# Will this change to a Trainium2 kernel pass its check?

The kernel runs 3 model parts in a row (loftr, wavlm, wan) on the 8 cores of one Trainium2 chip. It is written with Tile and Bass and kept as a source tree under src/, which a build step joins into one file. The check builds it, runs it in the instruction-level simulator with the race detector on, and compares the outputs with a reference. The source before the change passes.

## The change

~~~diff
--- a/src/common/exchange.py
+++ b/src/common/exchange.py
@@ -5,8 +5,8 @@
         incs = [cc.remote_dma_broadcast_einops(dst, src, remote_sem=got, **how) for got, (dst, src) in zip(cc.sems, pairs)]
         for got, inc, (dst, _) in zip(cc.sems, incs, pairs):
             cc.wait_inc(got, inc, acquire=[dst])
-def gather(tc, *pairs, pattern=GATHER):
-    _sends(tc, pairs, repeat=pattern)
+def gather(tc, *pairs, pattern=GATHER, stream=None):
+    _sends(tc, pairs, stream=stream, repeat=pattern)
 def scatter(tc, *pairs, pattern=SCATTER):
     _sends(tc, pairs, rearrange=pattern)
 def quiet_gather(tc, dst, src, pattern, after):
--- a/src/common/norms.py
+++ b/src/common/norms.py
@@ -3,7 +3,7 @@
 ACT = mybir.ActivationFunctionType
 def over_tiles(ap, kt):
     return ap.unsqueeze(1).to_broadcast([ap.shape[0], kt, ap.shape[-1]])
-def center_and_scale(h, *, x, xb, ready, ones, banks, c, sq, rs, out, kt, n, eps):
+def center_and_scale(h, *, x, xb, ready, ones, banks, c, sq, rs, out, kt, n, eps, fill=lambda n: None, gaps=(3, 5)):
     nc, pe, act, dve = h.nc, h.pe, h.act, h.dve
     d = float(kt * 128)
     b0, b1 = (b[:, 0:n] for b in banks)
@@ -11,6 +11,7 @@
         ready(k)
         ins = nc.tensor.matmul(b0, lhsT=ones, rhs=xb[:, k, :], start=k == 0, stop=k == kt - 1)
     summed = pe.up(ins)
+    fill(gaps[0])
     dve.wait(pe, summed)
     centred = dve.up(nc.vector.scalar_tensor_tensor(c, over_tiles(b0, kt), -1.0 / d, x, ALU.mult, ALU.add))
     act.wait(dve, centred)
@@ -19,6 +20,7 @@
     for k in range(kt):
         ins = nc.tensor.matmul(b1, lhsT=ones, rhs=sq[:, k, :], start=k == 0, stop=k == kt - 1)
     act.wait(pe, pe.up(ins))
+    fill(gaps[1])
     scale = rsqrt(h, rs, b1, 1.0 / d, eps)
     dve.wait(act, scale)
     return dve.up(nc.vector.tensor_tensor(out, c, over_tiles(rs, kt), ALU.mult))
--- a/src/common/warm.py
+++ b/src/common/warm.py
@@ -3,4 +3,9 @@
     for _ in range(count):
         ins = h.nc.tensor.matmul(bank[:, :], lhsT=k["ident"][:, :], rhs=rhs, start=True, stop=True)
     return h.pe.up(ins)
+def filler(h, k, bank):
+    def fill(count):
+        if count:
+            warm(h, k, bank, count)
+    return fill
 
--- a/src/loftr/attend.py
+++ b/src/loftr/attend.py
@@ -1,20 +1,21 @@
 from concourse import mybir
-from src.loftr.config import HEADS, KT, N, NA, PAIRS
+from src.loftr.config import KT, N, NA
 ALU, ACT = mybir.AluOpType, mybir.ActivationFunctionType
 BF16 = mybir.dt.bfloat16
-def inside(h, k, t, q):
+def inside(h, k, t):
     nc, pe, dve = h.nc, h.pe, h.dve
-    pe.wait(dve, q)
     mask = k["causal"][:, :].unsqueeze(1).to_broadcast([N, 6, N])
     for part in range(2):
         bank = h.bank[4 + part]
-        for i in range(3):
-            p = part * 3 + i
-            ins = nc.tensor.matmul(
-                bank[0:N, i * 160 : (i + 1) * 160], lhsT=t["l_kT"][:, p, :], rhs=t["l_qbd"][:, p, :, :], start=True, stop=True
-            )
+        for i in range(6):
+            head = part * 6 + i
+            for name, cols in (("l_qa", slice(0, NA)), ("l_qb", slice(NA, N))):
+                ins = nc.tensor.matmul(
+                    bank[0:N, i * N + cols.start : i * N + cols.stop], lhsT=t["l_kT"][:, head // 2, :], rhs=t[name][:, head, cols],
+                    start=True, stop=True,
+                )
         dve.wait(pe, pe.up(ins))
-        out = t["l_sm"][:, part * 6 : part * 6 + 6, :]
+        out = t["l_sm"][:, part * 6 : part * 6 + 6, 0:N]
         have = dve.up(nc.vector.tensor_tensor(out, bank[0:N, 0:480].rearrange("p (a n) -> p a n", n=N), mask, ALU.mult))
     return have
 def before(h, k, t):
@@ -33,17 +34,11 @@
         bank = h.bank[2 + part]
         for i in range(6):
             head = part * 6 + i
-            pair, hh = divmod(head, 2)
             out = bank[:, i * 65 : (i + 1) * 65]
-            nc.tensor.matmul(out[0:N], lhsT=t["l_sm"][:, head, :], rhs=t["l_v1"][:, head, :], start=True, stop=False, skip_group_check=True)
-            nc.tensor.matmul(
-                out[0:NA], lhsT=t["l_qbd"][:, pair, hh, 0:NA], rhs=t["l_pab"][:, pair * 65 : pair * 65 + 65],
-                start=False, stop=False, skip_group_check=True,
-            )
-            ins = nc.tensor.matmul(
-                out[NA:N], lhsT=t["l_qbd"][:, pair, hh, NA:N], rhs=t["l_pab"][:, 390 + pair * 65 : 390 + pair * 65 + 65],
-                start=False, stop=True, skip_group_check=True,
-            )
+            pab = t["l_pab"][:, :].rearrange("p (b k e) -> p b k e", b=2, e=65)
+            nc.tensor.matmul(out, lhsT=t["l_sm"][:, head, :], rhs=t["l_v1"][:, head, :], start=True, stop=False)
+            nc.tensor.matmul(out, lhsT=t["l_qa"][:, head, :], rhs=pab[:, 0, head // 2, :], start=False, stop=False)
+            ins = nc.tensor.matmul(out, lhsT=t["l_qb"][:, head, :], rhs=pab[:, 1, head // 2, :], start=False, stop=True)
         dve.wait(pe, pe.up(ins))
         src = bank[0:N, 0:390].rearrange("p (a e) -> p a e", e=65)
         den = t["l_rs"][0:N, part * 6 : part * 6 + 6]
--- a/src/loftr/close.py
+++ b/src/loftr/close.py
@@ -1,5 +1,6 @@
 from concourse import mybir
 from src.common import matmul, norms
+from src.common.warm import filler
 from src.loftr.config import B_M, EPS, G_M, KT, N
 ALU, ACT = mybir.AluOpType, mybir.ActivationFunctionType
 BF16 = mybir.dt.bfloat16
@@ -12,12 +13,13 @@
     x1 = dve.up(nc.vector.tensor_tensor(t["l_x1"][:, :, :], h.bank[5][:, 0:480].rearrange("p (k n) -> p k n", n=N), t["l_xT"][:, :, :], ALU.add))
     act.wait(dve, x1)
     return x1, act.up(nc.scalar.copy(t["l_x1b"][:, :, :], t["l_x1"][:, :, :]))
-def second_norm(h, k, t, x1b):
+def second_norm(h, k, t, x1b, between):
     norms.center_and_scale(
         h, x=t["l_x1"][:, :, :], xb=t["l_x1b"], ready=lambda i: i or h.pe.wait(h.act, x1b), ones=k["ones"][:, :],
         banks=(h.bank[1], h.bank[2]), c=t["l_c"][:, :, :], sq=t["l_sq"][:, :, :], rs=t["l_rs"][:, :],
-        out=t["l_n"][:, :, :], kt=KT, n=N, eps=EPS,
+        out=t["l_n"][:, :, :], kt=KT, n=N, eps=EPS, fill=filler(h, k, h.bank[3]), gaps=(3, 0),
     )
+    between()
     return norms.gain_and_bias(h, x=t["l_n"], out=t["l_h"], gain=k["vecs"][:, G_M : G_M + KT], bias=k["vecs"][:, B_M : B_M + KT], kt=KT)
 def feed_forward(h, k, t, have):
     nc, pe, act, dve = h.nc, h.pe, h.act, h.dve
--- a/src/loftr/front.py
+++ b/src/loftr/front.py
@@ -55,10 +55,9 @@
     act.wait(dve, low)
     up = act.up(nc.scalar.activation(e[:, :], e[:, :], ACT.Exp))
     dve.wait(act, up)
-    for rows, out in outs:
-        shape = dict(n=N)
-        z = bank[rows, 0:480].rearrange("p (k n) -> p k n", **shape)
-        x = e[rows, :].rearrange("p (k n) -> p k n", **shape)
+    for rows, out, cols in outs:
+        z = bank[rows, 0:480].rearrange("p (k n) -> p k n", n=N)[:, :, cols]
+        x = e[rows, :].rearrange("p (k n) -> p k n", n=N)[:, :, cols]
         ins = nc.vector.scalar_tensor_tensor(out, z, 1.0, x, ALU.add, ALU.max)
     return dve.up(ins)
 def _weights(h, s, name):
@@ -75,7 +74,7 @@
     matmul.bias_cols(nc, h.bank[3][:, 0:480], t["l_bias"][0:6, 1, :], k["pick80"], 6, N)
     keys = pe.up(matmul.weight_cols(nc, h.bank[3], t["l_wk"], hT, range(KT), 6, N, wait=_weights(h, s, "k")))
     vals = pe.up(matmul.token_rows(nc, h.bank[4:6], hT, t["l_wv"], t["l_bv"], k["ones"], KT, N, 384, wait=_weights(h, s, "v")))
-    kT = feature_map(h, h.bank[3], keys, t["l_e1"], [(slice(0, 128), t["l_kT"][:, :, :])])
+    kT = feature_map(h, h.bank[3], keys, t["l_e1"], [(slice(0, 128), t["l_kT"][:, :, :], slice(0, N))])
     act.wait(pe, vals)
     for part in range(2):
         src = h.bank[4 + part][0:N, 0:384].rearrange("p (a b) -> p a b", b=64)
@@ -85,10 +84,12 @@
     nc, pe = h.nc, h.pe
     matmul.bias_cols(nc, h.bank[6][:, 0:480], t["l_bias"][0:6, 0, :], k["pick80"], 6, N)
     qs = pe.up(matmul.weight_cols(nc, h.bank[6], t["l_wq"], t["l_h"], range(KT), 6, N))
-    return feature_map(
-        h, h.bank[6], qs, t["l_e2"],
-        [(slice(0, 64), t["l_qbd"][0:64, :, 0, :]), (slice(64, 128), t["l_qbd"][64:128, :, 1, :])],
-    )
+    outs = []
+    for half in range(2):
+        rows = slice(half * 64, half * 64 + 64)
+        for name, cols in (("l_qa", slice(0, NA)), ("l_qb", slice(NA, N))):
+            outs.append((rows, t[name][rows, half : 12 : 2, cols], cols))
+    return feature_map(h, h.bank[6], qs, t["l_e2"], outs)
 def states(h, k, t, kT, v1):
     nc, pe, act, dve = h.nc, h.pe, h.act, h.dve
     pe.wait(dve, kT)
--- a/src/loftr/layer.py
+++ b/src/loftr/layer.py
@@ -2,12 +2,15 @@
 from src.common.warm import warm
 from src.common.lanes import GELU, LN_EXP
 from src.loftr import attend, close, front
+from src.wan import crosskv
 def _names(t, *names):
     return [t["l_" + n] for n in names]
 def opening(h, s, k, t, ins):
     nc = h.nc
     with h.section("loftr_front", [*s.ring, s.small, s.rows]):
-        nc.gpsimd.memset(t["l_qbd"][:, :, :, :], 0.0)
+        nc.gpsimd.memset(t["l_qa"][:, :, :], 0.0)
+        nc.gpsimd.memset(t["l_qb"][:, :, :], 0.0)
+        nc.gpsimd.memset(t["l_sm"][:, :, 80:128], 0.0)
         zeroed = h.pool.up(nc.gpsimd.memset(t["l_v1"][:, :, :], 1.0))
         front.loads(h, s, k, t, ins)
         h.table(LN_EXP)
@@ -33,30 +36,38 @@
         h.dve.holds(*_names(t, "xT", "c", "sq", "rs", "n", "h", "kT", "e1", "v1", "send"), *used)
         h.dve.holds(*(k[n] for n in ("ident", "ones", "vecs")))
         h.act.holds(*_names(t, "c", "sq", "e1", "v1", "knat", "send", "n", "h"), k["vecs"], *used)
-        h.pool.holds(t["l_qbd"], *(k[n] for n in ("flip", "swap", "causal", "pick80", "pick64", "earlier", "every", "percore", "cols", "table", "eye")))
+        h.pool.holds(*_names(t, "qa", "qb", "sm"), *(k[n] for n in ("flip", "swap", "causal", "pick80", "pick64", "earlier", "every", "percore", "cols", "table", "eye")))
+def queries(h, k, t):
+    with h.section("loftr_queries"):
+        front.queries(h, k, t)
+        warm(h, k, h.bank[3], 4)
+        h.pe.holds(*_names(t, "wq", "h", "bias"), k["ident"], k["pick80"], h.bank[6], h.bank[3])
+        h.act.holds(t["l_e2"])
+        h.dve.holds(*_names(t, "e2", "qa", "qb"), h.bank[6])
 def inside(h, k, t):
     with h.section("loftr_inside"):
-        attend.inside(h, k, t, front.queries(h, k, t))
-        vectors.turn(h, k["vecs"], t["l_vrows"], 12, 24, k["ident"], h.bank[7])
-        warm(h, k, h.bank[3], 4)
-        h.pe.holds(*_names(t, "kT", "qbd", "vrows", "wq", "h", "bias"), k["ident"], k["pick80"], *h.bank[3:8])
-        h.act.holds(t["l_e2"])
-        h.dve.holds(*_names(t, "sm", "e2", "qbd"), k["causal"], k["vecs"], *h.bank[4:8])
+        attend.inside(h, k, t)
+        vectors.turn(h, k["vecs"], t["l_vrows"], 12, 24, k["ident"], h.bank[6])
+        h.pe.holds(*_names(t, "kT", "qa", "qb", "vrows"), k["ident"], *h.bank[4:7])
+        h.dve.holds(t["l_sm"], k["causal"], k["vecs"], *h.bank[4:7])
 def prefix(h, k, t):
     with h.section("loftr_prefix"):
         attend.before(h, k, t)
-        warm(h, k, h.bank[7], 10)
-        h.pe.holds(t["l_got"], k["earlier"], k["every"], k["ident"], *h.bank[0:2], h.bank[7])
+        h.pe.holds(t["l_got"], k["earlier"], k["every"], *h.bank[0:2])
         h.act.holds(t["l_pre"], h.bank[0])
         h.dve.holds(t["l_pre"], h.bank[1])
-def closing(h, k, t):
+def closing(h, k, t, n):
     with h.section("loftr_close"):
+        counts = []
+        banks = [h.bank[3], h.bank[4]]
         mixed = attend.mix(h, k, t)
         x1, x1b = close.project(h, k, t, mixed)
-        have = close.second_norm(h, k, t, x1b)
+        have = close.second_norm(h, k, t, x1b, lambda: counts.extend(crosskv.project(h, k, n, banks)))
         h.table(GELU)
+        crosskv.store(h, n, banks, counts)
+        h.pe.holds(n["n_memT"], n["n_wckv"], n["n_bckv"], at=counts[1])
         y = close.feed_forward(h, k, t, have)
-        h.pe.holds(*_names(t, "sm", "v1", "qbd", "pab", "mix", "mixT", "x1b", "sq", "h", "hid", "wo", "wup", "wdown", "bias"), *h.bank)
+        h.pe.holds(*_names(t, "sm", "v1", "qa", "qb", "pab", "mix", "mixT", "x1b", "sq", "h", "hid", "wo", "wup", "wdown", "bias"), *h.bank)
         h.pe.holds(*(k[n] for n in ("ident", "ones", "pick80")))
         h.dve.holds(*_names(t, "rs", "mix", "x1", "xT", "c", "sq", "n", "h", "y"), k["vecs"], *h.bank)
         h.act.holds(*_names(t, "mixT", "x1", "x1b", "c", "sq", "hid", "n", "h"), k["vecs"], *h.bank)
--- a/src/loftr/plan.py
+++ b/src/loftr/plan.py
@@ -19,14 +19,15 @@
     ("l_kT", [128, 6, 80], BF16, "AC", 9472),
     ("l_e1", [128, 480], F32, "AC", 10432),
     ("l_e2", [128, 480], F32, "AC", 12352),
-    ("l_qbd", [128, 6, 2, 80], BF16, "AC", 14272),
+    ("l_qa", [128, 12, 128], BF16, "WM", 0),
+    ("l_qb", [128, 12, 128], BF16, "WM", 3072),
     ("l_v1", [80, 12, 65], BF16, "AC", 16192),
     ("l_knat", [80, 768], BF16, "AC", 17760),
     ("l_send", [128, 780], BF16, "AC", 19296),
     ("l_got", [128, 780], BF16, "AC", 26496),
     ("l_pre", [128, 780], BF16, "AC", 28064),
     ("l_pab", [128, 780], BF16, "AC", 29632),
-    ("l_sm", [80, 12, 80], BF16, "AC", 33344),
+    ("l_sm", [80, 12, 128], BF16, "WM", 6144),
     ("l_x1", [128, 6, 80], F32, "AC", 36864),
     ("l_mix", [80, 768], BF16, "AC", 10432),
     ("l_mixT", [128, 6, 80], BF16, "AC", 12352),
--- a/src/schedule.py
+++ b/src/schedule.py
@@ -37,23 +37,24 @@
         loftr_front.later_loads(s, l, ins, ("o",))
     wavlm.zeros(h, k, w)
     exchange.scatter(tc, (l["l_got"][:, :], l["l_send"][:, :]), pattern=exchange.ROWS)
-    loftr.inside(h, k, l)
-    wan.mem_columns(h, k, n)
+    loftr.queries(h, k, l)
     with h.section("small_wavlm", [s.late]):
         wavlm_loads.small_loads(h, s.late, nc.scalar, k, w, ins)
     loftr.prefix(h, k, l)
     exchange.scatter(tc, (l["l_pab"][:, :], l["l_pre"][:, :]), pattern=exchange.ROWS)
-    wan.cross_project(h, k, n)
+    loftr.inside(h, k, l)
+    wan.mem_columns(h, k, n)
     with h.section("small_wan", [s.late]):
         wan_loads.vector_rows(h, s.late, nc.scalar, k["rows2"], ins)
     with s.block(h, "stream_wavlm", gate=l["l_pab"]):
         loftr_front.later_loads(s, l, ins, ("mup", "mdown"))
-        wavlm_loads.loads(s, w, ins)
-        wan_loads.slot_columns(h, s, n, ins)
+        wavlm_loads.loads(s, w, ins, ("k", "v", "q"))
+    loftr.closing(h, k, l, n)
+    with s.block(h, "stream_wavlm_o"):
+        wavlm_loads.loads(s, w, ins, ("o",))
     exchange.quiet_gather(
         tc, n["n_kv2g"][:, :, :, :, :].rearrange("p t a r c -> p (t a) r c"), flat(n["n_kvs2"], "p t a c -> p (t a) c"),
         "R p j c -> S p j R c", l["l_pab"][:, :])
-    loftr.closing(h, k, l)
     wavlm.vector_table(h, k, w)
     wan.cond(h, k, n)
     wavlm.project(h, s, k, w, l["l_y"], l["l_y"][:, :, 0:NA])
@@ -69,39 +70,41 @@
         wan_loads.late_small(h, s.late, nc.sync, n, ins)
     exchange.gather(tc, *((flat(w[f"w_xg{c}"]), flat3(w[f"w_nb{c}"])) for c in range(2)))
     wan.modulation(h, k, n)
-    exchange.gather(tc, (n["n_modg"][:, :].rearrange("p (r c) -> p r c", r=8), n["n_msend"][:, :]))
+    exchange.gather(tc, (n["n_modg"][:, :].rearrange("p (r c) -> p r c", r=8), n["n_msend"][:, :]), stream="mod")
     exchange.quiet_gather(tc, y0_all[:, :, :], l["l_ynat"][:, :], "R p f -> S R p f", w["w_xg1"][:, :, :, :])
-    with s.block(h, "stream_cross", gate=w["w_xg1"]):
-        wan_loads.square(s, n, ins, "cq", range(0, 3))
+    with s.block(h, "stream_slots", gate=w["w_xg1"]):
+        wan_loads.slot_columns(h, s, n, ins)
+        wan_loads.square(s, n, ins, "cq", range(0, 1))
     wavlm.feed_forward(h, k, w)
     exchange.scatter(tc, *((flat(w[f"w_parts{c}"]), flat(w[f"w_part{c}"])) for c in range(2)))
     wan.spread(h, k, n)
     wan.fold(h, n, range(0, 6))
     wan.keep_warm(h, k, 8)
     with s.block(h, "stream_o", gate=w["w_parts1"]):
-        wan_loads.square(s, n, ins, "o", range(0, 3))
+        wan_loads.square(s, n, ins, "cq", range(1, 3))
     wavlm.finish(h, k, w)
     wan.input_norm(h, k, n, w)
     exchange.gather(tc, (flat(n["n_ng"]), flat3(n["n_wn"])))
     wan.rope_tables(h, k, n)
     with s.block(h, "stream_cq", gate=n["n_ng"]):
         wan_loads.square(s, n, ins, "cq", range(3, 4))
-        wan_loads.square(s, n, ins, "o", range(3, 4))
-        wan_loads.square(s, n, ins, "co", range(0, 1))
+        wan_loads.square(s, n, ins, "o", range(0, 1))
     wan.keep_warm(h, k, 8)
     wan.queries_keys(h, k, n)
     exchange.gather(tc, (n["n_sg"][:, :], n["n_srow"][:, :]), pattern="R p f -> S (R p) f")
     wan.values_rope(h, k, n)
     wan.keep_warm(h, k, 6, bank=5)
     with s.block(h, "stream_co", gate=n["n_sg"]):
-        wan_loads.square(s, n, ins, "co", range(1, 4))
+        wan_loads.square(s, n, ins, "o", range(1, 4))
+        wan_loads.square(s, n, ins, "co", range(0, 2))
     wan.self_attention(h, k, n)
     exchange.scatter(tc, (flat(n["n_recv"]), flat(n["n_send"])))
     wan.keep_warm(h, k, 10)
     wan.zeros(h, n)
     wavlm.rows_out(h, k, w)
     wan.token_stages(h, k, n, w)
-    with s.block(h, "stream_ffn"):
+    with s.block(h, "stream_ffn", gate=n["n_recv"]):
+        wan_loads.square(s, n, ins, "co", range(2, 4))
         wan_loads.feed_forward(s, n, ins)
     exchange.gather(tc, *((flat(n[f"n_hg{c}"]), flat3(n[f"n_h3{c}"])) for c in range(4)))
     exchange.quiet_gather(tc, y1_all[:, :, :], w["w_ynat"][:, :], "R p f -> S R p f", n["n_hg3"][:, :, :, :])
--- a/src/wan/crosskv.py
+++ b/src/wan/crosskv.py
@@ -19,16 +19,21 @@
         have = lane.up(copy(t["n_memT"][:, b * 4 : b * 4 + 4, :], view.rearrange("p (k r) -> p k r", r=256)))
         pe.wait(lane, have)
 def project(h, k, t, banks):
-    nc, pe, act, dve = h.nc, h.pe, h.act, h.dve
+    nc, pe = h.nc, h.pe
+    counts = []
     for tt, bank in enumerate(banks):
         out = bank[:, 0:384]
         nc.tensor.matmul(out, lhsT=k["ones"][0:1, :], rhs=t["n_bckv"][0:1, :], start=True, stop=False)
         for kk in range(12):
             ins = nc.tensor.matmul(out, lhsT=t["n_memT"][:, kk, tt * 128 : tt * 128 + 128], rhs=t["n_wckv"][:, kk, :], start=False, stop=kk == 11)
-        done = pe.up(ins)
+        counts.append(pe.up(ins))
+    return counts
+def store(h, t, banks, counts):
+    nc, act, dve = h.nc, h.act, h.dve
+    for tt, bank in enumerate(banks):
         lane, copy = (act, nc.scalar.copy) if tt else (dve, nc.vector.tensor_copy)
-        lane.wait(pe, done)
-        lane.up(copy(t["n_kvs2"][:, tt, :, :], out.rearrange("p (a c) -> p a c", a=2)))
+        lane.wait(h.pe, counts[tt])
+        lane.holds(t["n_kvs2"], at=lane.up(copy(t["n_kvs2"][:, tt, :, :], bank[:, 0:384].rearrange("p (a c) -> p a c", a=2))))
 def keys(h, k, t, banks):
     nc, pe, act, dve = h.nc, h.pe, h.act, h.dve
     vecs = k["vecs2"]
--- a/src/wan/layer.py
+++ b/src/wan/layer.py
@@ -26,12 +26,6 @@
         h.pe.holds(*_names(t, "mem", "memT"), k["ident"], *h.bank[0:3])
         h.act.holds(t["n_memT"], h.bank[1])
         h.dve.holds(t["n_memT"], h.bank[0], h.bank[2])
-def cross_project(h, k, t):
-    with h.section("wan_cross_project"):
-        crosskv.project(h, k, t, h.bank[3:5])
-        h.pe.holds(*_names(t, "memT", "wckv", "bckv"), k["ones"], *h.bank[3:5])
-        h.act.holds(t["n_kvs2"], h.bank[4])
-        h.dve.holds(t["n_kvs2"], h.bank[3])
 def cross_keys(h, k, t):
     with h.section("wan_keys"):
         crosskv.keys(h, k, t, h.bank[0:3])
--- a/src/wan/tokens.py
+++ b/src/wan/tokens.py
@@ -1,6 +1,7 @@
 import math
 from concourse import mybir
 from src.common import attend, matmul, norms
+from src.common.warm import filler
 from src.wan.config import D, EPS, GATE1, KT, N, SCALE, SCALE2, SHIFT2
 ALU, ACT = mybir.AluOpType, mybir.ActivationFunctionType
 def tiles(bank, n=N):
@@ -107,7 +108,7 @@
     norms.center_and_scale(
         h, x=t["n_x3"][:, :, :], xb=t["n_x3b"], ready=lambda i: i % 6 or h.pe.wait(h.act, x3b[i // 6]), ones=k["ones"][:, :],
         banks=(h.bank[6], h.bank[7]), c=t["n_c"][:, :, :], sq=t["n_sq"][:, :, :], rs=t["n_rs"][:, :],
-        out=t["n_n"][:, :, :], kt=KT, n=N, eps=EPS,
+        out=t["n_n"][:, :, :], kt=KT, n=N, eps=EPS, fill=filler(h, k, h.bank[5]), gaps=(5, 8),
     )
     return norms.gain_and_bias(
         h, x=t["n_n"], out=None, gain=t["n_mods"][:, SCALE2 : SCALE2 + 12], bias=t["n_mods"][:, SHIFT2 : SHIFT2 + 12], kt=KT,
--- a/src/wavlm/close.py
+++ b/src/wavlm/close.py
@@ -1,5 +1,6 @@
 from concourse import mybir
 from src.common import ffn, matmul, norms
+from src.common.warm import filler
 from src.wavlm.config import B_A, B_M, EPS, G_A, G_M, KT, N
 ALU = mybir.AluOpType
 BF16 = mybir.dt.bfloat16
@@ -7,7 +8,7 @@
     norms.center_and_scale(
         h, x=t[x][:, :, :], xb=t[xb], ready=lambda i: i or h.pe.wait(h.act, count), ones=k["ones"][:, :],
         banks=(h.bank[6], h.bank[7]), c=t["w_c"][:, :, :], sq=t["w_sq"][:, :, :], rs=t["w_rs"][:, :],
-        out=t["w_c"][:, :, :], kt=KT, n=N, eps=EPS,
+        out=t["w_c"][:, :, :], kt=KT, n=N, eps=EPS, fill=filler(h, k, h.bank[2]),
     )
     return norms.gain_and_bias(h, x=t["w_c"], out=t[out], gain=k["vecs2"][:, gain : gain + KT], bias=k["vecs2"][:, bias : bias + KT], kt=KT)
 def project(h, k, t, x):
--- a/src/wavlm/qkv.py
+++ b/src/wavlm/qkv.py
@@ -3,8 +3,8 @@
 from src.common.stream import weight_view
 from src.wavlm.config import KT, N
 ALU, ACT = mybir.AluOpType, mybir.ActivationFunctionType
-def loads(s, t, ins):
-    for name in ("k", "v", "q", "o"):
+def loads(s, t, ins, names):
+    for name in names:
         s.halves(("w", name), t["w_w" + name], ins["wavlm_w_" + name], parts=1)
 def ffn_loads(s, t, ins):
     for name in ("up", "down"):
~~~

## Review

The change places the new tiles l_qa and l_qb and the moved l_sm in an area named WM, moves weight loads between stream blocks, and adds filler matmuls. What order of sections, transfers and stream blocks does src/schedule.py give?

~~~text
$ cat -n src/schedule.py | sed -n '1,80p'
1	from src.common import consts, exchange
2	from src.common.arena import Arena, BF16
3	from src.common.lanes import Hands, Lane
4	from src.common.stream import Stream
5	from src.loftr import front as loftr_front
6	from src.loftr import layer as loftr
7	from src.loftr import plan as loftr_plan
8	from src.loftr.config import NA, NB
9	from src.wan import layer as wan
10	from src.wan import loads as wan_loads
11	from src.wan import plan as wan_plan
12	from src.wavlm import layer as wavlm
13	from src.wavlm import plan as wavlm_plan
14	from src.wavlm import qkv as wavlm_loads
15	def flat(t, pattern="p a b c -> p a (b c)"):
16	    return t[:, :, :, :].rearrange(pattern)
17	def flat3(t):
18	    return t[:, :, :].rearrange("p a b -> p (a b)")
19	def run(tc, ins, outs):
20	    nc = tc.nc
21	    arena = Arena(nc)
22	    h = Hands(tc)
23	    s = Stream(tc)
24	    s.small, s.rows, s.late, s.v = (Lane(tc, None, n) for n in ("small", "rows", "late", "v"))
25	    k = arena.plan(consts.ROWS)
26	    l, w, n = arena.plan(loftr_plan.ROWS), arena.plan(wavlm_plan.ROWS), arena.plan(wan_plan.ROWS)
27	    ins = {name: v[:] for name, v in ins.items()}
28	    ins["table"] = nc.inline_tensor(consts.table_data(), name="table_in")[:, :]
29	    ins["percore"] = nc.inline_tensor(consts.per_core_data().reshape(8 * 128, consts.PER_CORE), name="percore_in")[:, :]
30	    y0_all = nc.dram_tensor("y0_all", [8, 80, 768], BF16)
31	    y1_all = nc.dram_tensor("y1_all", [8, 64, 768], BF16)
32	    loftr.opening(h, s, k, l, ins)
33	    with s.block(h, "stream_loftr", small=s.late):
34	        wan_loads.mem_rows(s, n, ins)
35	        wan_loads.cross_columns(s, n, ins)
36	        wan_loads.bias_rows(s.late, nc.sync, n, ins)
37	        loftr_front.later_loads(s, l, ins, ("o",))
38	    wavlm.zeros(h, k, w)
39	    exchange.scatter(tc, (l["l_got"][:, :], l["l_send"][:, :]), pattern=exchange.ROWS)
40	    loftr.inside(h, k, l)
41	    wan.mem_columns(h, k, n)
42	    with h.section("small_wavlm", [s.late]):
43	        wavlm_loads.small_loads(h, s.late, nc.scalar, k, w, ins)
44	    loftr.prefix(h, k, l)
45	    exchange.scatter(tc, (l["l_pab"][:, :], l["l_pre"][:, :]), pattern=exchange.ROWS)
46	    wan.cross_project(h, k, n)
47	    with h.section("small_wan", [s.late]):
48	        wan_loads.vector_rows(h, s.late, nc.scalar, k["rows2"], ins)
49	    with s.block(h, "stream_wavlm", gate=l["l_pab"]):
50	        loftr_front.later_loads(s, l, ins, ("mup", "mdown"))
51	        wavlm_loads.loads(s, w, ins)
52	        wan_loads.slot_columns(h, s, n, ins)
53	    exchange.quiet_gather(
54	        tc, n["n_kv2g"][:, :, :, :, :].rearrange("p t a r c -> p (t a) r c"), flat(n["n_kvs2"], "p t a c -> p (t a) c"),
55	        "R p j c -> S p j R c", l["l_pab"][:, :])
56	    loftr.closing(h, k, l)
57	    wavlm.vector_table(h, k, w)
58	    wan.cond(h, k, n)
59	    wavlm.project(h, s, k, w, l["l_y"], l["l_y"][:, :, 0:NA])
60	    exchange.gather(tc, (flat(w["w_kg"]), flat3(w["w_ks"])), (w["w_vg"][:, :, :], w["w_vs"][:, :]))
61	    loftr.rows_out(h, k, l)
62	    wan.cross_keys(h, k, n)
63	    wan.keep_warm(h, k, 8)
64	    wavlm.attention(h, s, k, w, l["l_y"], l["l_y"][:, :, 0:NA])
65	    with s.block(h, "stream_mod", gate=w["w_vg"], small=s.late):
66	        wan_loads.mod_columns(s, n, ins, 0)
67	        wan_loads.mod_columns(s, n, ins, 1)
68	        wavlm_loads.ffn_loads(s, w, ins)
69	        wan_loads.late_small(h, s.late, nc.sync, n, ins)
70	    exchange.gather(tc, *((flat(w[f"w_xg{c}"]), flat3(w[f"w_nb{c}"])) for c in range(2)))
71	    wan.modulation(h, k, n)
72	    exchange.gather(tc, (n["n_modg"][:, :].rearrange("p (r c) -> p r c", r=8), n["n_msend"][:, :]))
73	    exchange.quiet_gather(tc, y0_all[:, :, :], l["l_ynat"][:, :], "R p f -> S R p f", w["w_xg1"][:, :, :, :])
74	    with s.block(h, "stream_cross", gate=w["w_xg1"]):
75	        wan_loads.square(s, n, ins, "cq", range(0, 3))
76	    wavlm.feed_forward(h, k, w)
77	    exchange.scatter(tc, *((flat(w[f"w_parts{c}"]), flat(w[f"w_part{c}"])) for c in range(2)))
78	    wan.spread(h, k, n)
79	    wan.fold(h, n, range(0, 6))
80	    wan.keep_warm(h, k, 8)
~~~

Line 11 of src/schedule.py imports the plan of wan. Which tiles does src/wan/plan.py place in the area WM and at which offsets?

~~~text
$ cat -n src/wan/plan.py | sed -n '1,72p'
1	from src.common.arena import BF16, F32
2	ROWS = [
3	    ("n_wmod", [128, 12, 1152], BF16, "W1", 36864),
4	    *((f"n_wo{q}", [128, 3, 1536], BF16, "W1", 9216 * q) for q in range(4)),
5	    *((f"n_wcq{q}", [128, 3, 1536], BF16, "W1", 36864 + 9216 * q) for q in range(4)),
6	    *((f"n_wco{q}", [128, 3, 1536], BF16, "W2", 9216 * q) for q in range(4)),
7	    ("n_wup", [128, 12, 560], BF16, "W1", 0),
8	    ("n_wdown", [112, 5, 1536], BF16, "W1", 13440),
9	    *((f"n_hg{c}", [128, 8, 3, 64], BF16, "W1", 36864 + 3072 * c) for c in range(4)),
10	    *((f"n_part{c}", [128, 8, 3, 64], BF16, "W1", 49152 + 3072 * c) for c in range(4)),
11	    *((f"n_parts{c}", [128, 8, 3, 64], BF16, "W1", 61440 + 3072 * c) for c in range(4)),
12	    ("n_raw", [128, 12, 3, 256], BF16, "W1", 0),
13	    ("n_wckv", [128, 12, 384], BF16, "WM", 18432),
14	    ("n_wf", [128, 6, 6, 128], BF16, "WF", 0),
15	    ("n_mem", [128, 2, 1536], BF16, "W2", 36864),
16	    ("n_memT", [128, 12, 256], BF16, "W2", 27648),
17	    ("n_junk", [128, 1536], BF16, "W1", 66048),
18	    ("n_junk32", [128, 2, 3, 128], F32, "W2", 30720),
19	    ("n_kvs2", [128, 2, 2, 192], BF16, "AC", 31232),
20	    ("n_kv2g", [128, 2, 2, 8, 192], BF16, "WM", 0),
21	    ("n_k2T", [128, 12, 256], BF16, "WM", 12288),
22	    ("n_modg", [128, 72], F32, "CK", 15456),
23	    ("n_mods", [128, 72], F32, "CK", 15744),
24	    ("n_sc", [128, 12], BF16, "CK", 16032),
25	    ("n_mod0", [128, 12], BF16, "CK", 16064),
26	    ("n_bslot", [128, 8], F32, "CK", 16096),
27	    ("n_btmp", [128, 6], F32, "CK", 16320),
28	    ("n_msend", [128, 9], F32, "CK", 16160),
29	    ("n_gg", [128, 12], F32, "CK", 16224),
30	    ("n_r2", [128, 2], F32, "CK", 16288),
31	    ("n_bias", [12, 4, 128], BF16, "CK", 7264),
32	    ("n_bckv", [1, 384], BF16, "CK", 5152),
33	    ("n_wn", [128, 6, 64], BF16, "AC", 29888),
34	    ("n_ng", [128, 8, 6, 64], BF16, "W2", 18432),
35	    ("n_csn", [128, 12, 64], BF16, "W1", 64512),
36	    ("n_dup", [128, 12, 128], BF16, "W2", 24576),
37	    ("n_cs", [128, 2, 768], BF16, "WM", 24576),
38	    ("n_kq", [128, 1792], BF16, "AC", 0),
39	    ("n_rot", [128, 1792], BF16, "AC", 3584),
40	    ("n_sqr", [128, 2, 512], BF16, "AC", 7168),
41	    ("n_t1", [128, 2, 512], BF16, "AC", 9216),
42	    ("n_t2", [128, 2, 512], BF16, "AC", 33472),
43	    ("n_rk", [128, 512], F32, "AC", 11264),
44	    ("n_p", [128, 3, 512], BF16, "AC", 13312),
45	    ("n_v", [128, 4, 256], BF16, "AC", 16384),
46	    ("n_pT", [128, 4, 768], BF16, "WM", 18432),
47	    ("n_srow", [1, 1024], BF16, "AC", 25280),
48	    ("n_sg", [8, 1024], BF16, "AC", 31424),
49	    ("n_neg", [128, 6], F32, "AC", 23296),
50	    ("n_tot", [128, 6], F32, "AC", 23328),
51	    ("n_rq", [128, 6], F32, "AC", 23360),
52	    ("n_send", [128, 8, 2, 64], BF16, "AC", 18432),
53	    ("n_recv", [128, 8, 2, 64], BF16, "AC", 20480),
54	    ("n_mixB", [128, 4, 64], BF16, "AC", 22784),
55	    ("n_x2", [128, 12, 64], F32, "W2", 36864),
56	    ("n_x2b", [128, 12, 64], BF16, "W2", 39936),
57	    ("n_x3", [128, 12, 64], F32, "W2", 41472),
58	    ("n_x3b", [128, 12, 64], BF16, "W2", 44544),
59	    ("n_q2p", [128, 6, 4, 64], BF16, "AC", 0),
60	    ("n_p2", [128, 6, 256], BF16, "AC", 3072),
61	    ("n_pT2", [128, 12, 128], BF16, "AC", 6144),
62	    ("n_cmix", [128, 12, 64], BF16, "AC", 9216),
63	    ("n_c", [128, 12, 64], F32, "AC", 10752),
64	    ("n_sq", [128, 12, 64], BF16, "AC", 13824),
65	    ("n_n", [128, 12, 64], BF16, "AC", 15360),
66	    *((f"n_h3{c}", [128, 3, 64], BF16, "AC", 16896 + 384 * c) for c in range(4)),
67	    ("n_rs", [128, 64], F32, "AC", 22528),
68	    ("n_hid", [112, 5, 512], BF16, "WM", 18432),
69	    ("n_y", [128, 12, 64], BF16, "AC", 0),
70	    ("n_ynat", [128, 768], BF16, "AC", 3072),
71	    ("n_yall", [128, 8, 768], BF16, "WM", 0),
72	]
~~~

Lines 1 to 80 gave the order up to wan.keep_warm, and the diff and the plan put l_qa, l_qb, l_sm over n_kv2g in WM (0 to 9216 against 0 to 12288). Hazards: that overlap, banks 3 and 4 in closing, and co loads placed after token_stages. What stands after line 80?

~~~text
$ cat -n src/schedule.py | sed -n '78,119p'
78	    wan.spread(h, k, n)
79	    wan.fold(h, n, range(0, 6))
80	    wan.keep_warm(h, k, 8)
81	    with s.block(h, "stream_o", gate=w["w_parts1"]):
82	        wan_loads.square(s, n, ins, "o", range(0, 3))
83	    wavlm.finish(h, k, w)
84	    wan.input_norm(h, k, n, w)
85	    exchange.gather(tc, (flat(n["n_ng"]), flat3(n["n_wn"])))
86	    wan.rope_tables(h, k, n)
87	    with s.block(h, "stream_cq", gate=n["n_ng"]):
88	        wan_loads.square(s, n, ins, "cq", range(3, 4))
89	        wan_loads.square(s, n, ins, "o", range(3, 4))
90	        wan_loads.square(s, n, ins, "co", range(0, 1))
91	    wan.keep_warm(h, k, 8)
92	    wan.queries_keys(h, k, n)
93	    exchange.gather(tc, (n["n_sg"][:, :], n["n_srow"][:, :]), pattern="R p f -> S (R p) f")
94	    wan.values_rope(h, k, n)
95	    wan.keep_warm(h, k, 6, bank=5)
96	    with s.block(h, "stream_co", gate=n["n_sg"]):
97	        wan_loads.square(s, n, ins, "co", range(1, 4))
98	    wan.self_attention(h, k, n)
99	    exchange.scatter(tc, (flat(n["n_recv"]), flat(n["n_send"])))
100	    wan.keep_warm(h, k, 10)
101	    wan.zeros(h, n)
102	    wavlm.rows_out(h, k, w)
103	    wan.token_stages(h, k, n, w)
104	    with s.block(h, "stream_ffn"):
105	        wan_loads.feed_forward(s, n, ins)
106	    exchange.gather(tc, *((flat(n[f"n_hg{c}"]), flat3(n[f"n_h3{c}"])) for c in range(4)))
107	    exchange.quiet_gather(tc, y1_all[:, :, :], w["w_ynat"][:, :], "R p f -> S R p f", n["n_hg3"][:, :, :, :])
108	    wan.keep_warm(h, k, 10)
109	    wan.feed_forward(h, k, n)
110	    exchange.scatter(tc, *((flat(n[f"n_parts{c}"]), flat(n[f"n_part{c}"])) for c in range(4)))
111	    y0 = outs[0]
112	    nc.scalar.dma_start(out=y0[0:512, :].rearrange("(r p) f -> r p f", p=NA), in_=y0_all[:, 0:NA, :])
113	    nc.scalar.dma_start(out=y0[512:640, :].rearrange("(r p) f -> r p f", p=NB), in_=y0_all[:, NA:, :])
114	    nc.scalar.dma_start(out=outs[1][:, :].rearrange("(r p) f -> r p f", p=NA), in_=y1_all[:, :, :])
115	    wan.finish(h, k, n)
116	    exchange.gather(tc, (n["n_yall"][:, :, :], n["n_ynat"][:, :]))
117	    for half in range(2):
118	        dst = outs[2][:, half * 768 : half * 768 + 768].rearrange("(r p) f -> p r f", p=NA)
119	        (nc.sync, nc.scalar)[half].dma_start(out=dst, in_=n["n_yall"][half * 64 : half * 64 + 64, :, :])
~~~

Which banks does the feed-forward part of src/loftr/close.py write?

~~~text
$ cat -n src/loftr/close.py | sed -n '1,48p'
1	from concourse import mybir
2	from src.common import matmul, norms
3	from src.loftr.config import B_M, EPS, G_M, KT, N
4	ALU, ACT = mybir.AluOpType, mybir.ActivationFunctionType
5	BF16 = mybir.dt.bfloat16
6	def project(h, k, t, mixed):
7	    nc, pe, act, dve = h.nc, h.pe, h.act, h.dve
8	    matmul.bias_cols(nc, h.bank[5][:, 0:480], t["l_bias"][0:6, 2, :], k["pick80"], 6, N)
9	    pe.wait(act, mixed)
10	    done = pe.up(matmul.weight_cols(nc, h.bank[5], t["l_wo"], t["l_mixT"], range(KT), 6, N))
11	    dve.wait(pe, done)
12	    x1 = dve.up(nc.vector.tensor_tensor(t["l_x1"][:, :, :], h.bank[5][:, 0:480].rearrange("p (k n) -> p k n", n=N), t["l_xT"][:, :, :], ALU.add))
13	    act.wait(dve, x1)
14	    return x1, act.up(nc.scalar.copy(t["l_x1b"][:, :, :], t["l_x1"][:, :, :]))
15	def second_norm(h, k, t, x1b):
16	    norms.center_and_scale(
17	        h, x=t["l_x1"][:, :, :], xb=t["l_x1b"], ready=lambda i: i or h.pe.wait(h.act, x1b), ones=k["ones"][:, :],
18	        banks=(h.bank[1], h.bank[2]), c=t["l_c"][:, :, :], sq=t["l_sq"][:, :, :], rs=t["l_rs"][:, :],
19	        out=t["l_n"][:, :, :], kt=KT, n=N, eps=EPS,
20	    )
21	    return norms.gain_and_bias(h, x=t["l_n"], out=t["l_h"], gain=k["vecs"][:, G_M : G_M + KT], bias=k["vecs"][:, B_M : B_M + KT], kt=KT)
22	def feed_forward(h, k, t, have):
23	    nc, pe, act, dve = h.nc, h.pe, h.act, h.dve
24	    for lane, count in have:
25	        pe.wait(lane, count)
26	    hid = []
27	    for part in range(2):
28	        bank = h.bank[6 + part]
29	        matmul.bias_cols(nc, bank[:, 0:480], t["l_bias"][0:12, 4, :], k["pick80"], 6, N, first=part * 6)
30	        done = pe.up(matmul.weight_cols(nc, bank, t["l_wup"], t["l_h"], range(KT), 6, N, first=part * 6))
31	        act.wait(pe, done)
32	        hid.append(act.up(nc.scalar.activation(
33	            t["l_hid"][:, part * 6 : part * 6 + 6, :], bank[:, 0:480].rearrange("p (k n) -> p k n", n=N), ACT.Gelu_apprx_tanh)))
34	    matmul.bias_cols(nc, h.bank[0][:, 0:480], t["l_bias"][0:6, 3, :], k["pick80"], 6, N)
35	    for part in range(2):
36	        pe.wait(act, hid[part])
37	        ins = matmul.weight_cols(nc, h.bank[0], t["l_wdown"], t["l_hid"], range(6 * part, 6 * part + 6), 6, N, last=part == 1)
38	    done = pe.up(ins)
39	    dve.wait(pe, done)
40	    return dve.up(nc.vector.tensor_tensor(
41	        t["l_y"][:, :, :], h.bank[0][:, 0:480].rearrange("p (k n) -> p k n", n=N), t["l_x1"][:, :, :], ALU.add))
42	def token_major(h, k, t):
43	    nc, pe, act = h.nc, h.pe, h.act
44	    view = h.bank[1][0:N, 0:384].bitcast(BF16)
45	    for i in range(KT):
46	        ins = nc.tensor.transpose(view[:, i * 128 : (i + 1) * 128], t["l_y"][:, i, :], k["ident"][:, :])
47	    act.wait(pe, pe.up(ins))
48	    return act.up(nc.scalar.copy(t["l_ynat"][:, :], view))
~~~

Feed-forward in loftr/close.py names banks 6, 7 and 0 in lines 28 and 34, so banks 3 and 4 are not met there. The plan puts n_wco2 and n_wco3 at W2 18432 and 27648, and the change loads both in stream_ffn, below token_stages in the listing. Which weights does token_stages in src/wan/layer.py read, in which section, and which banks and tiles are in its holds?

~~~text
$ cat -n src/wan/layer.py | sed -n '80,119p'
80	        h.dve.holds(*_names(t, "v", "cs", "t1", "t2", "rot"), *h.bank[0:4], *h.bank[6:8])
81	def self_attention(h, k, t):
82	    with h.section("wan_selfatt"):
83	        keys, rq = selfatt.scales(h, k, t)
84	        selfatt.attention(h, k, t, keys, rq)
85	        h.pe.holds(*_names(t, "sg", "rot", "p", "v", "pT"), k["ones"], k["ident"], *h.bank)
86	        h.act.holds(*_names(t, "rk", "rq", "p", "neg", "tot", "pT", "send", "bslot"), *h.bank)
87	        h.dve.holds(*_names(t, "rk", "rq", "rot", "p", "neg", "tot", "pT", "send", "bslot"), k["percore"], *h.bank)
88	def zeros(h, t):
89	    with h.section("wan_zeros"):
90	        h.pool.up(h.nc.gpsimd.memset(t["n_q2p"][:, :, 1:3, :], 0.0))
91	        h.pool.holds(t["n_q2p"])
92	def token_stages(h, k, t, w):
93	    with h.section("wan_tokens"):
94	        x2b = tokens.output(h, k, t, w["w_y"][:, :, :])
95	        q = tokens.queries(h, k, t, x2b)
96	        cmix = tokens.cross(h, k, t, q)
97	        x3b = tokens.cross_output(h, k, t, cmix)
98	        tokens.second_norm(h, k, t, x3b)
99	        h.table(GELU)
100	        h.pe.holds(*_names(t, "mixB", "bias", "x2b", "sq", "q2p", "k2T", "p2", "pT2", "kv2g", "cmix", "wco0", "wco1", "wco2", "wco3", "x3b"))
101	        h.pe.holds(k["pick64"], k["ones"], k["ident"], *h.bank)
102	        h.act.holds(*_names(t, "x2", "x2b", "sq", "rs", "p2", "neg", "tot", "pT2", "cmix", "x3", "x3b", "c", "n", "mods"), *h.bank)
103	        h.dve.holds(*_names(t, "mixB", "x2", "mods", "q2p", "rs", "neg", "tot", "p2", "pT2", "cmix", "x3", "c", "n"), w["w_y"], *h.bank)
104	def feed_forward(h, k, t):
105	    with h.section("wan_ffn"):
106	        bias = k["vecs2"][:, B_UP : B_UP + 5]
107	        x = _names(t, *(f"hg{c}" for c in range(4)))
108	        have = ffn.up(h, x=x, w=t["n_wup"], bias=bias, hid=t["n_hid"], tiles=UP_TILES, rows=UP_ROWS, banks=h.bank)
109	        part = _names(t, *(f"part{c}" for c in range(4)))
110	        ffn.down(h, hid=t["n_hid"], w=t["n_wdown"], part=part, tiles=UP_TILES, rows=UP_ROWS, banks=h.bank, have=have, reuse=UP_TILES)
111	        h.pe.holds(*x, *_names(t, "wup", "wdown", "hid"), *h.bank)
112	        h.act.holds(t["n_hid"], k["vecs2"], *h.bank)
113	        h.dve.holds(*h.bank)
114	def finish(h, k, t):
115	    with h.section("wan_finish"):
116	        close.finish(h, k, t)
117	        h.pe.holds(*_names(t, "parts0", "parts1", "parts2", "parts3", "bias", "y"), k["pick64"], k["ident"], *h.bank[0:3])
118	        h.act.holds(*_names(t, "x2", "y", "ynat"), *h.bank[0:3])
119	        h.dve.holds(*_names(t, "x2", "x3", "mods"), *h.bank[0:3])
~~~

token_stages holds wco2 and wco3 in line 100 of src/wan/layer.py, while the change loads both below that section; tokens.cross_output had not been shown. Does cross_output read the co quarters, and how do its waits stand?

~~~text
$ cat -n src/wan/tokens.py | sed -n '77,114p'
77	    for part in range(2):
78	        bank = h.bank[part]
79	        pe.wait(*done[part])
80	        for i in range(6):
81	            head = part * 6 + i
82	            for rt in range(2):
83	                v = t["n_kv2g"][:, rt, 1, :, :].rearrange("p r c -> p (r c)")
84	                ins = nc.tensor.matmul(
85	                    bank[:, i * N : i * N + N], lhsT=v[:, head * 128 : head * 128 + 128],
86	                    rhs=t["n_pT2"][:, (head // 2) * 2 + rt, (head % 2) * N : (head % 2) * N + N], start=rt == 0, stop=rt == 1,
87	                )
88	        mixed = pe.up(ins)
89	        lane, copy = (act, nc.scalar.copy) if part else (dve, nc.vector.tensor_copy)
90	        lane.wait(pe, mixed)
91	        have.append((lane, lane.up(copy(t["n_cmix"][:, part * 6 : part * 6 + 6, :], tiles(bank)))))
92	    return have
93	def cross_output(h, k, t, cmix):
94	    nc, pe, act, dve = h.nc, h.pe, h.act, h.dve
95	    done = matmul.square(
96	        h, banks=h.bank[2:4], w=quarters(t, "co"), x=t["n_cmix"], bias=t["n_bias"][:, 2, :], pick=k["pick64"],
97	        ready=halves(lambda c: pe.wait(*c), cmix))
98	    x3b = []
99	    for b in range(2):
100	        cols = slice(6 * b, 6 * b + 6)
101	        dve.wait(pe, done[b])
102	        x3 = dve.up(nc.vector.tensor_tensor(t["n_x3"][:, cols, :], tiles(h.bank[2 + b]), t["n_x2"][:, cols, :], ALU.add))
103	        act.wait(dve, x3)
104	        x3b.append(act.up(nc.scalar.copy(t["n_x3b"][:, cols, :], t["n_x3"][:, cols, :])))
105	    return x3b
106	def second_norm(h, k, t, x3b):
107	    norms.center_and_scale(
108	        h, x=t["n_x3"][:, :, :], xb=t["n_x3b"], ready=lambda i: i % 6 or h.pe.wait(h.act, x3b[i // 6]), ones=k["ones"][:, :],
109	        banks=(h.bank[6], h.bank[7]), c=t["n_c"][:, :, :], sq=t["n_sq"][:, :, :], rs=t["n_rs"][:, :],
110	        out=t["n_n"][:, :, :], kt=KT, n=N, eps=EPS,
111	    )
112	    return norms.gain_and_bias(
113	        h, x=t["n_n"], out=None, gain=t["n_mods"][:, SCALE2 : SCALE2 + 12], bias=t["n_mods"][:, SHIFT2 : SHIFT2 + 12], kt=KT,
114	        chunks=[t[f"n_h3{c}"] for c in range(4)])
~~~

matmul.square in lines 95 to 97 of src/wan/tokens.py reads the co quarters and its ready waits name act and dve counts. Which library file reports a read of unwritten or reused memory?

~~~text
$ grep -rnE 'uninitiali[sz]ed|never.written|not been written|read of .*(unwritten|stale|freed|reused)|stale (read|bytes|data)' lib/concourse
(library or docs, not printed)
~~~

The co reads in src/wan/tokens.py lines 95 to 97 stand above the new loads. What do the docs say of reads of memory that nothing wrote, or that another tensor at the same address wrote, in Tile and the simulator?

~~~text
$ grep -rnE '[Uu]ninit|unwritten|never written|overlap.*tensor|alloc_sbuf_tensor_at|same bytes' docs
(library or docs, not printed)
~~~

Where in src/ are co loads, wco tiles and square loads placed, so that any other load of co quarters 2 and 3 would be seen?

~~~text
$ grep -rnE 'wco|"co"|def square|n_w\{|memT|l_sm|n_kv2g|kv2g"' src
src/wan/tokens.py:9:    return lambda k: t[f"n_w{name}{k // 3}"][:, k % 3, :]
src/wan/tokens.py:83:                v = t["n_kv2g"][:, rt, 1, :, :].rearrange("p r c -> p (r c)")
src/wan/tokens.py:96:        h, banks=h.bank[2:4], w=quarters(t, "co"), x=t["n_cmix"], bias=t["n_bias"][:, 2, :], pick=k["pick64"],
src/wan/layer.py:26:        h.pe.holds(*_names(t, "mem", "memT"), k["ident"], *h.bank[0:3])
src/wan/layer.py:27:        h.act.holds(t["n_memT"], h.bank[1])
src/wan/layer.py:28:        h.dve.holds(t["n_memT"], h.bank[0], h.bank[2])
src/wan/layer.py:32:        h.pe.holds(*_names(t, "memT", "wckv", "bckv"), k["ones"], *h.bank[3:5])
src/wan/layer.py:38:        h.pe.holds(t["n_kv2g"], k["ident"], *h.bank[0:3])
src/wan/layer.py:39:        h.act.holds(*_names(t, "kv2g", "junk", "r2", "gg", "k2T"), *h.bank[0:3])
src/wan/layer.py:40:        h.dve.holds(*_names(t, "kv2g", "gg", "r2", "k2T"), k["vecs2"], *h.bank[0:3])
src/wan/layer.py:100:        h.pe.holds(*_names(t, "mixB", "bias", "x2b", "sq", "q2p", "k2T", "p2", "pT2", "kv2g", "cmix", "wco0", "wco1", "wco2", "wco3", "x3b"))
src/wan/crosskv.py:19:        have = lane.up(copy(t["n_memT"][:, b * 4 : b * 4 + 4, :], view.rearrange("p (k r) -> p k r", r=256)))
src/wan/crosskv.py:27:            ins = nc.tensor.matmul(out, lhsT=t["n_memT"][:, kk, tt * 128 : tt * 128 + 128], rhs=t["n_wckv"][:, kk, :], start=False, stop=kk == 11)
src/wan/crosskv.py:38:        src = t["n_kv2g"][:, tt, 0, :, :].rearrange("p r c -> p (r c)")
src/wan/crosskv.py:43:        src = t["n_kv2g"][:, tt, 0, :, :].rearrange("p r c -> p (r c)")
src/wan/crosskv.py:54:                src = t["n_kv2g"][:, tt, 0, :, :].rearrange("p r c -> p (r c)")[:, head * 128 : head * 128 + 128]
src/wan/plan.py:6:    *((f"n_wco{q}", [128, 3, 1536], BF16, "W2", 9216 * q) for q in range(4)),
src/wan/plan.py:16:    ("n_memT", [128, 12, 256], BF16, "W2", 27648),
src/wan/plan.py:20:    ("n_kv2g", [128, 2, 2, 8, 192], BF16, "WM", 0),
src/wan/loads.py:38:def square(s, t, ins, name, parts):
src/wan/loads.py:41:        s.load(t[f"n_w{name}{q}"][:, :, :], src[:, 3 * q : 3 * q + 3, :], t[f"n_w{name}{q}"])
src/schedule.py:54:        tc, n["n_kv2g"][:, :, :, :, :].rearrange("p t a r c -> p (t a) r c"), flat(n["n_kvs2"], "p t a c -> p (t a) c"),
src/schedule.py:90:        wan_loads.square(s, n, ins, "co", range(0, 1))
src/schedule.py:97:        wan_loads.square(s, n, ins, "co", range(1, 4))
src/common/matmul.py:38:def square(h, *, banks, w, x, bias, pick, ready, n=64):
src/loftr/plan.py:29:    ("l_sm", [80, 12, 80], BF16, "AC", 33344),
src/loftr/attend.py:17:        out = t["l_sm"][:, part * 6 : part * 6 + 6, :]
src/loftr/attend.py:38:            nc.tensor.matmul(out[0:N], lhsT=t["l_sm"][:, head, :], rhs=t["l_v1"][:, head, :], start=True, stop=False, skip_group_check=True)
~~~

The src grep shows co loads at schedule.py lines 90 and 97 before the change, so after it quarters 2 and 3 have their one load in stream_ffn. The docs grep pointed to 02-tile.md lines 154 and 160 on aliases and done.

~~~text
$ cat -n docs/trainium-docs/programming-models/02-tile.md | sed -n '146,172p'
(library or docs, not printed)
~~~

loftr/close.py showed project on bank 5 and the filler of the change on bank 3. Which engine reads banks 2 and 3 in mix, and does project wait for it before the filler writes bank 3?

~~~text
$ cat -n src/loftr/attend.py | sed -n '20,59p'
20	def before(h, k, t):
21	    nc, pe, act, dve = h.nc, h.pe, h.act, h.dve
22	    got, pre = t["l_got"], t["l_pre"]
23	    a = pe.up(nc.tensor.matmul(h.bank[0][:, 0:390], lhsT=k["earlier"][:, :], rhs=got[:, 0:390], start=True, stop=True))
24	    nc.tensor.matmul(h.bank[1][:, 0:390], lhsT=k["every"][:, :], rhs=got[:, 0:390], start=True, stop=False)
25	    b = pe.up(nc.tensor.matmul(h.bank[1][:, 0:390], lhsT=k["earlier"][:, :], rhs=got[:, 390:780], start=False, stop=True))
26	    act.wait(pe, a)
27	    act.up(nc.scalar.copy(pre[:, 0:390], h.bank[0][:, 0:390]))
28	    dve.wait(pe, b)
29	    dve.up(nc.vector.tensor_copy(pre[:, 390:780], h.bank[1][:, 0:390]))
30	def mix(h, k, t):
31	    nc, pe, act, dve = h.nc, h.pe, h.act, h.dve
32	    for part in range(2):
33	        bank = h.bank[2 + part]
34	        for i in range(6):
35	            head = part * 6 + i
36	            pair, hh = divmod(head, 2)
37	            out = bank[:, i * 65 : (i + 1) * 65]
38	            nc.tensor.matmul(out[0:N], lhsT=t["l_sm"][:, head, :], rhs=t["l_v1"][:, head, :], start=True, stop=False, skip_group_check=True)
39	            nc.tensor.matmul(
40	                out[0:NA], lhsT=t["l_qbd"][:, pair, hh, 0:NA], rhs=t["l_pab"][:, pair * 65 : pair * 65 + 65],
41	                start=False, stop=False, skip_group_check=True,
42	            )
43	            ins = nc.tensor.matmul(
44	                out[NA:N], lhsT=t["l_qbd"][:, pair, hh, NA:N], rhs=t["l_pab"][:, 390 + pair * 65 : 390 + pair * 65 + 65],
45	                start=False, stop=True, skip_group_check=True,
46	            )
47	        dve.wait(pe, pe.up(ins))
48	        src = bank[0:N, 0:390].rearrange("p (a e) -> p a e", e=65)
49	        den = t["l_rs"][0:N, part * 6 : part * 6 + 6]
50	        dve.then(nc.vector.tensor_scalar(den, src[:, :, 64], 1e-6, None, ALU.add))
51	        dve.then(nc.vector.reciprocal(den, den))
52	        out = t["l_mix"][:, part * 384 : part * 384 + 384].rearrange("p (a e) -> p a e", e=64)
53	        have = dve.up(nc.vector.tensor_tensor(out, src[:, :, 0:64], den.unsqueeze(2).to_broadcast([N, 6, 64]), ALU.mult))
54	    pe.wait(dve, have)
55	    view = h.bank[4][:, 0:240].bitcast(BF16)
56	    for i in range(KT):
57	        ins = nc.tensor.transpose(view[:, i * N : (i + 1) * N], t["l_mix"][:, i * 128 : (i + 1) * 128], k["ident"][0:N, 0:N])
58	    act.wait(pe, pe.up(ins))
59	    return act.up(nc.scalar.copy(t["l_mixT"][:, :, :], view.rearrange("p (k n) -> p k n", n=N)))
~~~

attend.mix reads banks 2 and 3 by dve and bank 4 by act, and project waits on act mixed, so the filler on bank 3 follows. The grep in lib named bass_interp_rust.pyi line 453 and timeline_sim.py line 176 for check_uninitialized_reads. Do the simulator's stubs tell whether an access is checked against the tensor that last wrote the bytes?

~~~text
$ grep -rnE '(different|another|other|wrong) (tensor|memory location|memloc|owner)|uninit|Uninit|never wrote|overwritten|owner|InvalidRead|BadRead|shadow' lib/concourse/bass_interp_rust.pyi
(library or docs, not printed)
~~~

The stubs list two shadow memories and say at line 462 that reads of unwritten bytes or of another tensor's bytes raise by default. That applies to n_wco2 and n_wco3. Does the check of the changed kernel stop at the read of n_wco2?

## Verdict

1. The change moves the loads of n_wco2 and n_wco3 from stream_co (src/schedule.py line 97), ahead of self_attention, into stream_ffn, below wan.token_stages (line 103).
2. token_stages reads them: cross_output (src/wan/tokens.py lines 95 to 97) calls matmul.square with quarters "co", and src/wan/layer.py line 100 holds wco0 to wco3. The grep over src/ shows two co loads (lines 90 and 97); after the change quarters 2 and 3 are loaded in stream_ffn alone.
3. Before, the loads preceded the section. Now they stand below it. The gate n_recv is given to the block of the loads; no cycle is seen.
4. At the read, n_wco2 (W2 18432 to 27648) covers n_ng and n_dup; n_wco3 (27648 to 36864) covers n_junk32, a float32 tile. The simulator's stubs say that reading another tensor's bytes raises by default, so the read of n_wco2 likely stops the run before any NaN counts.
5. n_kv2g (WM 0 to 12288) over l_qa, l_qb and l_sm: its gather stands below closing, whose holds list these tiles; open, likely ordered.
6. Banks 3 and 4 in closing: feed-forward uses 6, 7 and 0, and mix precedes through act and dve waits; closed.

Forecast: bad read.

## The check

~~~text
tile_stack_loftr_wavlm_wan.py: 37 modules, 1889 lines
E   concourse.bass_interp.WorkerFailure: Worker process crashed during simulation: 1 (exit code 1), 2 (exit code 1), 3 (exit code 1), 4 (exit code 1), 5 (exit code 1), 6 (exit code 1), 7 (exit code 1), 8 (exit code 1)
E   Worker 1 raised RuntimeError: Attempt to read data for sbuf tensor timed_kernel/n_wco2_195 (id: 108) accessed memory that's potentially conflicting with
E     - timed_kernel/n_ng_233 (debug: Some(OpDebugInfo(OpDebugInfoData { op_name: None, tensorizer_id: None, filename: Some("tile_stack_loftr_wavlm_wan.py"), lineno: Some(25), bass_funcname: Some("common_arena__Arena.place"), kernel_name: Some("test_tile_stack_loftr_wavlm_wan:timed_kernel"), 
E    [len(self.mem_ids) = 186]
E   caused by RuntimeError: in instruction I-2851: OpDebugInfo(OpDebugInfoData { op_name: None, tensorizer_id: None, filename: Some("tile_stack_loftr_wavlm_wan.py"), lineno: Some(222), bass_funcname: Some("common_matmul__weight_cols"), kernel_name: Some("test_tile_stack_loftr_wavlm_wan:timed_kernel"), 
E   (The other workers' errors are in this exception's `raised`, and on stderr.)
1 failed
~~~

## Finding the cause

The run stopped where the PE read n_wco2 while its bytes held n_ng, as the message names both. In the changed src/schedule.py, at which lines do the stream blocks, token_stages and the square loads now stand, and does any line above token_stages load co quarters 2 and 3?

~~~text
$ grep -rnE 's\.block|wan_loads\.|token_stages|self_attention|n_recv|wan\.zeros|rows_out' src/schedule.py
33:    with s.block(h, "stream_loftr", small=s.late):
34:        wan_loads.mem_rows(s, n, ins)
35:        wan_loads.cross_columns(s, n, ins)
36:        wan_loads.bias_rows(s.late, nc.sync, n, ins)
48:        wan_loads.vector_rows(h, s.late, nc.scalar, k["rows2"], ins)
49:    with s.block(h, "stream_wavlm", gate=l["l_pab"]):
53:    with s.block(h, "stream_wavlm_o"):
62:    loftr.rows_out(h, k, l)
66:    with s.block(h, "stream_mod", gate=w["w_vg"], small=s.late):
67:        wan_loads.mod_columns(s, n, ins, 0)
68:        wan_loads.mod_columns(s, n, ins, 1)
70:        wan_loads.late_small(h, s.late, nc.sync, n, ins)
75:    with s.block(h, "stream_slots", gate=w["w_xg1"]):
76:        wan_loads.slot_columns(h, s, n, ins)
77:        wan_loads.square(s, n, ins, "cq", range(0, 1))
83:    with s.block(h, "stream_o", gate=w["w_parts1"]):
84:        wan_loads.square(s, n, ins, "cq", range(1, 3))
89:    with s.block(h, "stream_cq", gate=n["n_ng"]):
90:        wan_loads.square(s, n, ins, "cq", range(3, 4))
91:        wan_loads.square(s, n, ins, "o", range(0, 1))
97:    with s.block(h, "stream_co", gate=n["n_sg"]):
98:        wan_loads.square(s, n, ins, "o", range(1, 4))
99:        wan_loads.square(s, n, ins, "co", range(0, 2))
100:    wan.self_attention(h, k, n)
101:    exchange.scatter(tc, (flat(n["n_recv"]), flat(n["n_send"])))
103:    wan.zeros(h, n)
104:    wavlm.rows_out(h, k, w)
105:    wan.token_stages(h, k, n, w)
106:    with s.block(h, "stream_ffn", gate=n["n_recv"]):
107:        wan_loads.square(s, n, ins, "co", range(2, 4))
108:        wan_loads.feed_forward(s, n, ins)
~~~

The message names weight_cols of src/common/matmul.py as the reader and n_wco2 as the tensor. In src/wan/loads.py, what do square and feed_forward load, and in which order?

~~~text
$ cat -n src/wan/loads.py | sed -n '1,57p'
1	from concourse import bass
2	from src.common.stream import weight_view
3	from src.wan.config import B_MOD, B_SLOT, B_UP, COND, G_CK, G_CQ, G_SLOT
4	def slots(me):
5	    return (me // 2) * 3 + (me % 2) * 2, (me // 2) * 3 + 1
6	def vector_rows(h, lane, engine, rows, ins):
7	    lane.holds(rows)
8	    def up(dst, src):
9	        lane.up(engine.dma_start(out=dst, in_=src), 16)
10	    def lines(name):
11	        return ins["wan_" + name].rearrange("(n p) -> n p", p=128)
12	    up(rows[COND : COND + 12, :], ins["wan_cond"].rearrange("o (n p) -> (o n) p", p=128))
13	    up(rows[B_MOD : B_MOD + 9, :], lines("b_mod"))
14	    heads = slots(h.me(engine))
15	    for i, name in enumerate(("b_q", "b_k", "b_v")):
16	        for j in range(2):
17	            up(rows[B_SLOT + 2 * i + j : B_SLOT + 2 * i + j + 1, :], lines(name)[bass.ds(heads[j], 1), :])
18	    for i, name in enumerate(("g_qn", "g_kn")):
19	        for j in range(2):
20	            up(rows[G_SLOT + 2 * i + j : G_SLOT + 2 * i + j + 1, :], lines(name)[bass.ds(heads[j], 1), :])
21	    up(rows[G_CQ : G_CQ + 12, :], lines("g_cqn"))
22	    up(rows[G_CK : G_CK + 12, :], lines("g_ckn"))
23	    up(rows[B_UP : B_UP + 5, 0:112], ins["wan_b_up"].rearrange("(n p) -> n p", p=112))
24	def mem_rows(s, t, ins):
25	    s.halves(("n", "mem"), t["n_mem"], ins["wan_mem"], parts=1)
26	def cross_columns(s, t, ins):
27	    for i, name in enumerate(("w_ck", "w_cv")):
28	        s.load(t["n_wckv"][:, :, i * 192 : i * 192 + 192], weight_view(ins["wan_" + name]), t["n_wckv"])
29	def mod_columns(s, t, ins, part):
30	    src = weight_view(ins["wan_w_mod"])
31	    rows = slice(6 * part, 6 * part + 6)
32	    s.load(t["n_wmod"][:, rows, :], src[:, rows, :], t["n_wmod"])
33	def slot_columns(h, s, t, ins):
34	    me = h.me(h.nc.sync)
35	    first = (me // 2) * 3 + me % 2
36	    for i, name in enumerate(("w_q", "w_k", "w_v")):
37	        s.load(t["n_raw"][:, :, i, :], weight_view(ins["wan_" + name])[:, :, bass.ds(first * 128, 256)], t["n_raw"])
38	def square(s, t, ins, name, parts):
39	    src = weight_view(ins["wan_w_" + name])
40	    for q in parts:
41	        s.load(t[f"n_w{name}{q}"][:, :, :], src[:, 3 * q : 3 * q + 3, :], t[f"n_w{name}{q}"])
42	def feed_forward(s, t, ins):
43	    s.load(t["n_wup"][:, :, :], weight_view(ins["wan_w_up"]), t["n_wup"])
44	    s.load(t["n_wdown"][:, :, :], ins["wan_w_down"].rearrange("(k p) n -> p k n", p=112), t["n_wdown"])
45	def bias_rows(lane, engine, t, ins):
46	    for i, name in enumerate(("b_ck", "b_cv")):
47	        lane.up(engine.dma_start(out=t["n_bckv"][0:1, i * 192 : i * 192 + 192], in_=ins["wan_" + name].unsqueeze(0)), 16)
48	    lane.holds(t["n_bckv"])
49	def late_small(h, lane, engine, t, ins):
50	    for i, name in enumerate(("b_o", "b_cq", "b_co", "b_down")):
51	        lane.up(engine.dma_start(out=t["n_bias"][:, i, :], in_=ins["wan_" + name].rearrange("(n p) -> n p", p=128)), 16)
52	    half = h.me(engine) % 2
53	    for i, name in enumerate(("cos", "sin")):
54	        src = ins["wan_" + name].rearrange("(a p) d -> p a d", p=128)
55	        lane.up(engine.dma_start(out=t["n_csn"][:, i * 6 : i * 6 + 4, :], in_=src), 16)
56	        lane.up(engine.dma_start(out=t["n_csn"][:, i * 6 + 4 : i * 6 + 6, :], in_=src[:, bass.ds(half * 2, 2), :]), 16)
57	    lane.holds(t["n_bias"], t["n_csn"])
~~~

Line 107 of src/schedule.py holds the load of co quarters 2 and 3, two lines below token_stages in line 105. Does a block of its own above token_stages, still gated by n_recv, let the kernel pass?

The message names a read of n_wco2 whose bytes conflict with n_ng, raised in weight_cols of src/common/matmul.py. src/wan/plan.py places n_wco2 at W2 18432 with 9216 bytes and n_ng at W2 18432 with 6144 bytes. cross_output in src/wan/tokens.py (line 96 before the change) reads the co quarters inside token_stages, line 105 of src/schedule.py. The change gave stream_co (line 99) the co quarters 0 and 1 and put quarters 2 and 3 into stream_ffn (line 107), below token_stages. The section read n_wco2 over n_ng's bytes, and no load of n_wco2 stood above the section. The cure is to trace these two loads ahead of token_stages, still behind the arrival of n_recv.

~~~diff
--- a/src/schedule.py
+++ b/src/schedule.py
@@ -102,9 +102,10 @@
     wan.keep_warm(h, k, 10)
     wan.zeros(h, n)
     wavlm.rows_out(h, k, w)
+    with s.block(h, "stream_co_late", gate=n["n_recv"]):
+        wan_loads.square(s, n, ins, "co", range(2, 4))
     wan.token_stages(h, k, n, w)
     with s.block(h, "stream_ffn", gate=n["n_recv"]):
-        wan_loads.square(s, n, ins, "co", range(2, 4))
         wan_loads.feed_forward(s, n, ins)
     exchange.gather(tc, *((flat(n[f"n_hg{c}"]), flat3(n[f"n_h3{c}"])) for c in range(4)))
     exchange.quiet_gather(tc, y1_all[:, :, :], w["w_ynat"][:, :], "R p f -> S R p f", n["n_hg3"][:, :, :, :])
~~~

The read of n_wco2 likely finds its own bytes, since the loads of quarters 2 and 3 are then traced ahead of token_stages and the section waits for them. The kernel likely passes; the open points are the stream "mod" and the filler in bank 2.

~~~text
tile_stack_loftr_wavlm_wan.py: 37 modules, 1890 lines
Relative error of output 0 in the simulator: 3.018e-03
Relative error of output 1 in the simulator: 8.437e-03
Relative error of output 2 in the simulator: 8.072e-03
1 passed
~~~

The fix was run again with one part left out at a time (lines of the changed kernel):
- src/schedule.py:105: needed; without it: E   concourse.bass_interp.WorkerFailure: Worker process crashed during simulation: 1 (exit code 1), 2 (exit code 1), 3 (exit code 1), 4 (exit code 1), 5 (exit code 1), 6 (exit code 1), 7 (exit code 1)
- src/schedule.py:107: not needed, the check passes without it.

What is left of the fix, which passes:

~~~diff
--- a/src/schedule.py
+++ b/src/schedule.py
@@ -102,6 +102,8 @@
     wan.keep_warm(h, k, 10)
     wan.zeros(h, n)
     wavlm.rows_out(h, k, w)
+    with s.block(h, "stream_co_late", gate=n["n_recv"]):
+        wan_loads.square(s, n, ins, "co", range(2, 4))
     wan.token_stages(h, k, n, w)
     with s.block(h, "stream_ffn", gate=n["n_recv"]):
         wan_loads.square(s, n, ins, "co", range(2, 4))
~~~

## Why

The change moved the loads of co quarters 2 and 3 in src/schedule.py from stream_co, above wan.token_stages, to stream_ffn, below it. That section reads them: cross_output in src/wan/tokens.py passes quarters "co" to matmul.square. src/wan/plan.py places n_wco2 and n_ng both at W2 18432, and the first run stopped at a read of n_wco2 in weight_cols, naming n_ng as potentially conflicting. The remaining patch only adds the block stream_co_late, with both loads, above token_stages and passes; its gate was not tried apart from its loads. The crash with the block left out of the full fix had neither load, and its printed line names no tensor. In these runs, the check failed with quarters 2 and 3 loaded only below their reader; the source before the change and the versions that passed load every co quarter above it.

Read before the verdict: src/schedule.py:1-80, src/wan/plan.py:1-72, src/schedule.py:78-119, src/loftr/close.py:1-48, src/wan/layer.py:80-119, src/wan/tokens.py:77-114, docs/trainium-docs/programming-models/02-tile.md:146-172, src/loftr/attend.py:20-59.
